# Will this change to a Trainium2 kernel pass its check?

The kernel runs 3 model parts in a row (dino, conformer, roberta) on the 8 cores of one Trainium2 chip. It is written with Tile and Bass and kept as a source tree under src/, which a build step joins into one file. The check builds it, runs it in the instruction-level simulator with the race detector on, and compares the outputs with a reference. The source before the change passes.

## The change

~~~diff
--- a/src/dino/project.py
+++ b/src/dino/project.py
@@ -76,7 +76,7 @@
 def prefetch(k):
     k.enter("project")
     n = k.left("w_gate", 1) + EARLY_PIECES
-    k.stream.burst(n, depth=lambda i: 3 if i < 7 else 4, after=k.chunk_stored)
+    k.stream.burst(n, depth=lambda i: 3 if i < 7 else 2 if i < 12 else 3 if i < 16 else 4, after=k.chunk_stored)
 class ProjectSteps(Steps):
     def __init__(self, k):
         self.k, self.scaled = k, None
--- a/src/roberta/steps.py
+++ b/src/roberta/steps.py
@@ -75,12 +75,11 @@
             "t": lambda: norm.transpose(n),
         }[kind]()
 FIRST = """
-    TA0 cA0@a TA1 cA1 kA0 TA2 cA2@a exp TA3 cA3 kA1 kA2 kA3 KeA0@a KeA1 qA0 qA1 TB0 cB0@a TB1 cB1 qA2 TB2 cB2@a TB3 cB3 qA3
-    QeA0@a QeA1 rt0
-    kB0 kB1 kB2 kB3 KeB0@a KeB1 rt1 rsA rsB qB0 qB1 qB2 qB3 QeB1@a QeB0@a VA0 SA1 MA1 SA0 VB0 VA1 VB1 VB2 mTA1 MA0 mTA0 mcA0
-    SB0 MB0 STA0 PA0 mcA1@a VB3 VA2 VA3 VeA@a STA1 PA1 SB1 VeB PVA0 DA0 mTB0 mcB0 PVA1 RA1 xTA0 xcA0@a STB0 PB0 DA1 RA0
-    xTA1 xcA1 OA10 OA11 uA1@a OA0 OA1 uA0@a MB1 mTB1 mcB1 PVB0 STB1 PB1 DB0 xTB0 xcB0@a z2 PVB1 DB1 aA1
-    RB1 z1 w14 xTB1 xcB1@a OB10 OB11 uB1@a RB0 OB0 OB1 uB0@a aA0 gA@e nA0 gelu tA0 nA1 tA1 eA4@a tA2 eA0 eA6
+    TA0 cA0@a TA1 cA1 kA0 TA2 cA2@a exp TA3 cA3 kA1 kA2 kA3 KeA0 KeA1@a qA0 qA1 TB0 cB0@a TB1 cB1 qA2 TB2 cB2@a TB3 cB3 qA3
+    QeA0 QeA1@a rt0 rt1 kB0 kB1 kB2 kB3 KeB0 KeB1@a VA0 SA0 MA0 SA1 MA1 VB0 VA1 VB1 VA2 mTA0 mcA0@a mTA1 mcA1 VB2
+    STA0 PA0 STA1 VA3 VeA@a PA1 VB3 VeB rsA qB0 qB1 PVA0 DA0 PVA1 DA1 qB2 xTA0 xcA0@a xTA1 xcA1 qB3 QeB0 QeB1@a RA1 RA0
+    rsB SB0 MB0 SB1 MB1 OA10 OA11 uA1@a OA0 OA1 uA0@a mTB0 mTB1 mcB0 mcB1 RB1 RB0 STB0 PB0 STB1 PB1 PVB0 DB0 w14 PVB1 DB1
+    aA1 xTB0 xcB0@a xTB1 xcB1 OB10 OB11 uB1@a OB0 OB1 uB0@a aA0 gA@e nA0 gelu tA0 nA1 tA1 eA4@a tA2 eA0 eA6
     eA1 eA7 eA2 eA3 upA ry eA5@a yA0 yA1 yA2 geA4 geA5 geA6 geA0 geA1 geA7 yA3 geA12 geA8 geA9 geA2 geA3 geA13
     geA10 geA14 geA15 geA11
 """
--- a/src/roberta/traffic.py
+++ b/src/roberta/traffic.py
@@ -32,10 +32,13 @@
     half_a = lambda y: y.rearrange("(t h p) d -> h p t d", t=TEXTS, h=2)[0]
     k.y.landed((("rows", 0, 0, None), 0, half_a))
     k.y.store((0, half_a))
+    first, last = LAST_PARTS
     landing = {ch: ROWS.index((1, ch)) for ch in LAST_PARTS}
     of_text = lambda t, ch: lambda y: y[256 * t + P : 256 * t + 2 * P, col(ch)]
+    of_two = lambda t, ch: lambda y: y.rearrange("(t h p) d -> h p t d", t=TEXTS, h=2)[1][:, t::2, col(ch)]
     k.y.landed(*((("rows", 1, ch, t), landing[ch], of_text(t, ch)) for ch in LAST_PARTS for t in range(TEXTS)))
     k.ex.settle(*k.program.sections.values())
-    for texts, queue in (((1, 3), ENG.Activation), ((0, 2), ENG.SP)):
-        k.y.store(*((landing[ch], of_text(t, ch)) for ch in LAST_PARTS for t in texts), queue=queue)
+    for t, queue in ((1, ENG.Activation), (0, ENG.SP)):
+        parts = of_two(t, first), of_text(t, last), of_text(t + 2, last)
+        k.y.store(*zip((landing[first], landing[last], landing[last]), parts), queue=queue)
 
~~~

## Review

The diff reorders the FIRST step list in src/roberta/steps.py, changes the burst depth in src/dino/project.py and merges stores in src/roberta/traffic.py. Which methods do the letters T, c, K, Q, V, S, M, P, r, O, u and w of FIRST call?

~~~text
$ cat -n src/roberta/steps.py | sed -n '1,80p'
1	from src.common.names import ACTF
2	from src.common.norm import INVERSE_ROOT
3	from src.common.steps import Steps
4	from src.roberta.attention import Attention
5	from src.roberta.ffn import Ffn
6	from src.roberta.norm import Norm
7	from src.roberta.start import input_T, input_T_read, output_rows, rows_times_gain, start_residual
8	TABLES = {"gelu": ACTF.Gelu_apprx_tanh, "root": INVERSE_ROOT}
9	class LayerSteps(Steps):
10	    def __init__(self, k, layer, prev):
11	        self.k, self.layer, self.prev = k, layer, prev
12	        self.att, self.ffn = Attention(k, layer), Ffn(k, layer)
13	        self.norms = {}
14	    def norm(self, site, X):
15	        if (site, X) not in self.norms:
16	            self.norms[site, X] = Norm(self.k, site, self.layer, X)
17	        return self.norms[site, X]
18	    def ffn_side(self):
19	        return self if self.ffn.started or self.prev is None else self.prev
20	    def step(self, kind, X, n, engine):
21	        k, att, ffn, on_act = self.k, self.att, self.ffn, engine == "a"
22	        if kind in TABLES:
23	            return k.nc.scalar.preload_act_table(TABLES[kind])
24	        if kind == "exp":
25	            return k.nc.scalar.preload_act_table_set("natural_log_exp_and_others")
26	        if kind in ("a", "g", "n", "t", "e", "r", "fa", "fz", "fc", "fg", "fn", "ft", "fe", "fr"):
27	            site = int(kind[0] == "f")
28	            owner = self.ffn_side() if site else self
29	            return self.norm_step(owner.norm(site, X), kind[-1], n, on_act, engine)
30	        return {
31	            "w": lambda: k.burst(n, after=k.last_pe),
32	            "z": lambda: k.warm_bank(n),
33	            "T": lambda: input_T(k, X, n),
34	            "c": lambda: input_T_read(k, X, n, on_act),
35	            "k": lambda: att.qk_piece("w_k", X, n),
36	            "q": lambda: att.qk_piece("w_q", X, n),
37	            "rt": lambda: rows_times_gain(k, n),
38	            "rs": lambda: start_residual(k, X),
39	            "ry": lambda: output_rows(k),
40	            "V": lambda: att.v_mm(X, (2 * n, 2 * n + 1)),
41	            "Ve": lambda: att.v_evac(X, on_act),
42	            "K": lambda: att.qk_mm("w_k", X, (n,)),
43	            "Q": lambda: att.qk_mm("w_q", X, (n,)),
44	            "Ke": lambda: att.qk_evac("w_k", X, n, on_act),
45	            "Qe": lambda: att.qk_evac("w_q", X, n, on_act),
46	            "S": lambda: att.scores(X, n),
47	            "M": lambda: att.row_max(X, n),
48	            "mT": lambda: att.max_T(X, n),
49	            "mc": lambda: att.max_T_evac(X, n, on_act),
50	            "ST": lambda: att.probs_mm(X, n),
51	            "P": lambda: att.probs_exp(X, n),
52	            "PV": lambda: att.values(X, n),
53	            "D": lambda: att.divide(X, n),
54	            "xT": lambda: att.mix_T(X, n),
55	            "xc": lambda: att.mix_T_evac(X, n, on_act),
56	            "R": lambda: att.o_residual(X, n),
57	            "O": lambda: att.o_mm(X, n // 10, n % 10),
58	            "u": lambda: att.o_send(X, n, on_act),
59	            "up": lambda: ffn.up_first(X),
60	            "y": lambda: ffn.up_second(X, n),
61	            "ge": lambda: ffn.gelu_four(X, *divmod(n, 4)),
62	            "dn": lambda: ffn.down_mm(X, n // 10, range(4 * (n % 10), 4 * (n % 10) + 4)),
63	            "DN": lambda: ffn.down_both(X, range(4 * n, 4 * n + 4)),
64	            "fu": lambda: self.ffn_side().ffn.down_send(X, n),
65	        }[kind]()
66	    def norm_step(self, norm, kind, n, on_act, engine):
67	        return {
68	            "e": lambda: norm.evacuate(n, on_act),
69	            "r": lambda: norm.residual(self.k.nc.gpsimd if engine == "p" else self.k.nc.vector),
70	            "a": lambda: norm.add(n),
71	            "z": lambda: norm.sum(n),
72	            "c": lambda: norm.count(n),
73	            "g": lambda: norm.aggregate_last() if on_act else norm.aggregate(engine),
74	            "n": lambda: norm.normalize(n),
75	            "t": lambda: norm.transpose(n),
76	        }[kind]()
77	FIRST = """
78	    TA0 cA0@a TA1 cA1 kA0 TA2 cA2@a exp TA3 cA3 kA1 kA2 kA3 KeA0@a KeA1 qA0 qA1 TB0 cB0@a TB1 cB1 qA2 TB2 cB2@a TB3 cB3 qA3
79	    QeA0@a QeA1 rt0
80	    kB0 kB1 kB2 kB3 KeB0@a KeB1 rt1 rsA rsB qB0 qB1 qB2 qB3 QeB1@a QeB0@a VA0 SA1 MA1 SA0 VB0 VA1 VB1 VB2 mTA1 MA0 mTA0 mcA0
~~~

Step letters resolve in src/roberta/steps.py lines 31-58: T and c are input_T and input_T_read, and most of the rest are methods of Attention, imported on line 4; the lines did not show which engines run them. Which PSUM banks and SBUF tiles does scores take?

~~~text
$ cat -n src/roberta/attention.py | sed -n '1,80p'
1	import concourse.bass as bass
2	from src.common.elementwise import add, multiply
3	from src.common.matmul import Sums, accumulate, side_by_side
4	from src.common.names import ACTF, BF16, F32, P
5	from src.common.softmax import highest
6	from src.common.sync import follow, unordered
7	from src.common.turn import copy, repeat, scale_shift
8	from src.roberta.config import COLS, DH, DL, H, KD, KO, T, VP, col, half
9	from src.roberta.traffic import send
10	class Attention:
11	    def __init__(self, k, layer):
12	        self.k, self.layer = k, layer
13	        self.qT = k.at("acts").tile([P, 4, T], BF16, name="qT")
14	        self.kT = k.at("acts").tile([P, 4, T], BF16, name="kT")
15	        self.v = k.v_tiles[layer % 2]
16	        self.ps, self.mT, self.pT, self.mix, self.mixT = {}, {}, {}, {}, {}
17	        self.sums, self.v_evacuated = [Sums(k.nc, COLS) for _ in range(2)], []
18	    def index(self, X, on_act):
19	        if self.layer:
20	            return X
21	        own = self.k.program.index("scalar" if on_act else "vector")
22	        return own.other if X else own.side
23	    def tokens(self, X, on_act):
24	        return half(X) if self.layer else bass.ds(self.index(X, on_act) * P, P)
25	    def v_mm(self, X, kks=range(KD)):
26	        k = self.k
27	        if kks[0] == 0:
28	            self.ps["v", X] = k.bank([P, DL])
29	        x, w = lambda kk: k.x_T[:, kk, half(X)], lambda kk: k.qkv(self.layer, "w_v", kk, slice(0, DL))
30	        k.last_pe = accumulate(k.nc, self.ps["v", X][:], x, w, kks, first=kks[0] == 0, last=kks[-1] == KD - 1)
31	    def v_evac(self, X, on_act):
32	        ps, X = self.ps["v", X], self.index(X, on_act)
33	        v = self.v[:, X : X + 1] if self.layer else self.v[:, bass.ds(X, 1)]
34	        dst = v[:, :, :, 0:DH].rearrange("p o h e -> p (o h) e")
35	        evacuated = copy(self.k.nc, dst, ps[:].rearrange("p (h e) -> p h e", h=H), on_act)
36	        for other in self.v_evacuated:
37	            unordered(self.k.tc, evacuated, other, "the other half")
38	        self.v_evacuated.append(evacuated)
39	        self.k.release(ps)
40	    def chunk(self, name, kk, c):
41	        return self.k.qkv(self.layer, name, kk, slice(P * c, P * (c + 1)))
42	    def qk_mm(self, name, X, chunks=range(4)):
43	        k = self.k
44	        for c in chunks:
45	            g, i = divmod(c, 2)
46	            if i == 0:
47	                self.ps[name, X, g] = k.bank([P, 2, P])
48	            ps = self.ps[name, X, g]
49	            w, x = lambda kk: self.chunk(name, kk, c), lambda kk: k.x_T[:, kk, half(X)]
50	            k.last_pe = accumulate(k.nc, ps[:, i, :], w, x, range(KD))
51	    def qk_piece(self, name, X, q):
52	        k = self.k
53	        if q == 0:
54	            for g in range(2):
55	                self.ps[name, X, g] = k.bank([P, 2, P])
56	        slots = [self.ps[name, X, g][:, i, :] for g in range(2) for i in range(2)]
57	        for kk in (2 * q, 2 * q + 1):
58	            w, x = lambda kk, c: self.chunk(name, kk, c), lambda kk: k.x_T[:, kk, half(X)]
59	            k.last_pe = side_by_side(k.nc, slots, 2, w, x, kk, range(KD))
60	    def qk_evac(self, name, X, g, on_act):
61	        k, ps = self.k, self.ps[name, X, g]
62	        dst, bias = (self.qT, "b_q") if name == "w_q" else (self.kT, "b_k")
63	        cs, qkv, tokens = slice(2 * g, 2 * g + 2), k.params.qkv, self.tokens(X, on_act)
64	        if on_act:
65	            for i in range(2):
66	                c = 2 * g + i
67	                scale_shift(k.nc, dst[:, c, tokens], ps[:, i, :], None, qkv(bias, self.layer, s=c), on_act)
68	        else:
69	            both = repeat(qkv.cols[:, cs, qkv.at[bias] + self.layer], P)
70	            add(k.nc, dst[:, cs, tokens], ps[:], both)
71	        k.release(ps)
72	    def scores(self, X, g):
73	        k = self.k
74	        s = self.ps["s", X, g] = k.bank([P, 2, 2, T], n=2)
75	        for pair in range(2):
76	            for par in range(2):
77	                rows = slice(64 * par, 64 * (par + 1))
78	                c = 2 * g + pair
79	                k.mm(s[:, par, pair, :], self.qT[rows, c, half(X)], self.kT[rows, c, :], True, True)
80	    def row_max(self, X, g):
~~~

In src/roberta/attention.py, lines 67 and 70 write layer 0's qT tokens at the place that line 24 picks by a runtime index from lines 18-22, while scores (line 79) reads qT at half(X). Open hazards: SA0 and SA1 now stand before qB and QeB, so qT may be read unwritten; PSUM banks may be held longer; burst depth; stores. What do row_max, max_T, probs_mm and values read?

~~~text
$ cat -n src/roberta/attention.py | sed -n '80,155p'
80	    def row_max(self, X, g):
81	        s, m = self.ps["s", X, g], self.k.negm_tiles[2 * X + g]
82	        highest(self.k.nc, m[:].rearrange("p (a b) -> p a b", a=2)[:, :, 0:2], s[:], negate=True)
83	        self.k.release(s)
84	    def max_T(self, X, g):
85	        k = self.k
86	        ps = self.ps["mT", X, g] = k.bank([P, P], BF16)
87	        k.transpose(ps[:], k.negm_tiles[2 * X + g][:], k.const.ident[:])
88	    def max_T_evac(self, X, g, on_act):
89	        k, ps = self.k, self.ps["mT", X, g]
90	        t = self.mT[X, g] = k.at("small").tile([P, P], BF16, name="mT", tag="mT")
91	        copy(k.nc, t[:], ps[:], on_act)
92	        k.release(ps)
93	    def probs_mm(self, X, g):
94	        k = self.k
95	        st = self.ps["st", X, g] = k.bank([P, 2, 2, 2, P], n=2)
96	        for pair in range(2):
97	            for par in range(2):
98	                rows = slice(64 * par, 64 * (par + 1))
99	                shift = self.mT[X, g][rows, :].unsqueeze(1).to_broadcast([64, 2, P])
100	                k.mm(st[:, par, pair, :, :], k.sel[rows, pair, :], shift, True, False)
101	            for kc in range(2):
102	                for par in range(2):
103	                    rows = slice(64 * par, 64 * (par + 1))
104	                    c = 2 * g + pair
105	                    k.mm(st[:, par, pair, kc, :], self.kT[rows, c, half(kc)], self.qT[rows, c, half(X)], False, kc == 1)
106	    def probs_exp(self, X, g):
107	        k, st = self.k, self.ps["st", X, g]
108	        p = self.pT[X, g] = k.at("prob").tile([P, 2, 2, 2, P], BF16, name="pT", tag="pT")
109	        flat = lambda t: t[:].rearrange("p a b c q -> p (a b c q)")
110	        k.nc.scalar.activation(flat(p), flat(st), ACTF.Exp, scale=0.125)
111	        k.release(st)
112	    def values(self, X, g):
113	        k = self.k
114	        ps = self.ps["pv", X, g] = k.bank([P, 4, VP])
115	        for i in range(4):
116	            pair, par = divmod(i, 2)
117	            p, v = lambda kc: self.pT[X, g][:, par, pair, kc, :], lambda kc: self.v[:, kc, 4 * g + i, 0 : DH + 1]
118	            for kc in range(2):
119	                k.last_pe = accumulate(k.nc, ps[:, i, 0 : DH + 1], p, v, (kc,), first=kc == 0, last=kc == 1)
120	                while self.v_evacuated:
121	                    follow(k.tc, k.last_pe, self.v_evacuated.pop(), "both halves of the values")
122	    def divide(self, X, g):
123	        k, nc = self.k, self.k.nc
124	        ps = self.ps["pv", X, g]
125	        mix = self.mix[X, g] = k.at("small").tile([P, 256], BF16, name="mix", tag="mix")
126	        rec = k.at("small").tile([P, 4], F32, name="rec", tag="rec")
127	        nc.vector.reciprocal(rec[:], ps[:, :, DH])
128	        multiply(nc, mix[:].rearrange("p (h e) -> p h e", h=4), ps[:, :, 0:DH], repeat(rec[:], DH))
129	        k.release(ps)
130	    def mix_T(self, X, g):
131	        k = self.k
132	        if X not in self.mixT:
133	            self.mixT[X] = k.at("small").tile([P, KO, P], BF16, name="mixT", tag="mixT")
134	        ps = self.ps["xT", X, g] = k.bank([P, 2, P], BF16)
135	        for j in range(2):
136	            k.transpose(ps[:, j, :], self.mix[X, g][:, P * j : P * (j + 1)], k.const.ident[:])
137	    def mix_T_evac(self, X, g, on_act):
138	        k, ps = self.k, self.ps["xT", X, g]
139	        for j in range(2):
140	            bias = k.params.qkv("b_v", self.layer, s=2 * g + j)
141	            scale_shift(k.nc, self.mixT[X][:, 2 * g + j, :], ps[:, j, :], None, bias, on_act)
142	        k.release(ps)
143	    def o_residual(self, X, ch):
144	        k, sums = self.k, self.sums[X]
145	        self.ps["o", X, ch] = k.bank([P, 512])
146	        sums.begin(ch, self.ps["o", X, ch])
147	        k.last_pe = sums.add_rows(ch, k.const.half, k.res[0, X])
148	    def o_mm(self, X, ch, g):
149	        mix, w_o = lambda kk: self.mixT[X][:, kk, :], lambda kk, cols: self.k.o(self.layer, kk, cols)
150	        self.k.last_pe = self.sums[X].add(ch, mix, w_o, range(2 * g, 2 * g + 2), last=g == 1)
151	    def o_send(self, X, ch, on_act=True):
152	        k, ps = self.k, self.ps["o", X, ch]
153	        copy(k.nc, k.u[0, X][:, col(ch)], ps[:], on_act)
154	        k.release(ps)
155	        send(k, 0, X, ch, k.u[0, X])
~~~

In the same file the runtime index of lines 18-22 takes own.side for X = 0 and own.other for X = 1, from k.program.index. Where are side and other set, and from which core number, so that the half that QeA fills on each core can be named?

~~~text
$ grep -rnE '\.side\b|\.other\b|def index|side=|side,|def half|other=' src
src/main.py:57:                beside=lambda rows: conformer_stages.release(conformer, rows),
src/dino/params.py:30:    side = k.program.index("sync").side
src/dino/units.py:44:        self.side = SideJobs(k.program, self.pe, self.dve)
src/dino/units.py:84:            sec.pe.reach(sec.side.stored, sec.v_job[j, h])
src/dino/units.py:128:    side = k.program.index("vector").other if peer else k.program.index("vector").side
src/dino/units.py:137:        out = blocks[:, :, bass.ds(side, 1), :].rearrange("q b o t -> q (b o) t")
src/dino/units.py:139:    sec.side.do(matmuls, store, own_bank is not None)
src/dino/plan.py:96:                start = (side.other if half else side.side) * FH + row
src/dino/plan.py:97:                cols = bass.ds(side.side * width + first, width)
src/dino/attention.py:64:        sec.v_job.update({(t, h): sec.side.n for t in tiles for h in range(h0, h0 + n)})
src/dino/attention.py:66:    return sec.side.in_pieces([lambda first=first: matmuls(first) for first in range(0, KT, step)], store)
src/dino/attention.py:101:        yield from sec.side.in_pieces([turn], store)
src/dino/attention.py:103:        sec.last_v = sec.side.n
src/dino/attention.py:110:            sec.pe.reach(sec.side.stored, swapped)
src/dino/attention.py:120:        swapped, pieces_done = sec.side.n + 1, AHEAD
src/dino/attention.py:144:                while sec.side.open:
src/dino/attention.py:149:                mixA_job = sec.side.n
src/dino/attention.py:174:        finished(sec.side.filled, sec.last_v, k.w_qkv, k.h, k.vec.rows, k.ffn_vec.rows)
src/dino/attention.py:175:        finished(sec.side.stored, sec.last_v, k.vec.cols, k.ffn_vec.cols)
src/dino/attention.py:176:        finished(sec.side.stored, mixA_job, k.mixA)
src/dino/attention.py:177:        finished(sec.side.stored, sec.side.n, k.mixB, k.mix, k.side_ps, k.acc_ps, k.const.ident, k.bias_qkv)
src/dino/attention.py:178:        finished(sec.side.filled, sec.side.n)
src/dino/gate_up.py:46:    k.ex.swap("x2", *((flat(k.x2h[1][:, ours]), lambda side, x2=x2: x2[:, 1 - side, :]) for ours, x2 in residual_runs(k)))
src/dino/gate_up.py:53:        own = x2[:, bass.ds(k.program.index("vector").side, 1), :].rearrange("p o (m t) -> p (o m) t", t=TL)
src/common/rows.py:10:        return self._part(self.layer.program.index("vector").side, cols)
src/common/rows.py:12:        return self._part(self.layer.program.index("vector").other, cols)
src/common/rows.py:13:    def _part(self, side, cols):
src/common/rows.py:14:        return self.parts[:, bass.ds(side, 1), cols].rearrange("p o n -> p (o n)")
src/common/rows.py:16:        part = lambda side: self.parts[:, side, cols]
src/common/program.py:10:        self.side = engine.snap(self.rank % 2)
src/common/program.py:11:        self.other = engine.snap(1 - self.side)
src/common/program.py:27:    def index(self, engine):
src/roberta/config.py:18:def half(X):
src/roberta/layer.py:40:def layers(k, send_input, beside, stores):
src/roberta/start.py:37:    rows = k.scaled_rows[:, bass.ds(index.other if X else index.side, 1), :].rearrange("p o d -> p (o d)")
src/roberta/attention.py:18:    def index(self, X, on_act):
src/roberta/attention.py:22:        return own.other if X else own.side
src/conformer/traffic.py:43:    for side, last, step in ((0, 0, -1), (1, CORES - 1, 1)):
src/conformer/traffic.py:45:        dst = lambda r, side=side, last=last: recv[:, side if r == last else 1 - side, :, :]
src/conformer/traffic.py:46:        edge = lambda r, side=side, last=last: zero if r == last else src[:, side, :, :]
(41 lines in all)
~~~

src/common/program.py lines 10-11 set side to rank % 2 and other to 1 - side; probs_mm (src/roberta/attention.py line 105) also reads qT at half(X). Which input rows do TA and TB place in which half of x_T in layer 0?

~~~text
$ cat -n src/roberta/start.py | sed -n '1,60p'
1	import concourse.bass as bass
2	from src.common.elementwise import add, multiply
3	from src.common.names import BF16, P
4	from src.common.turn import repeat, scale_shift
5	from src.roberta.config import D, DH, VP, feat, half
6	def selector(k):
7	    k.sel = k.at("sel").tile([P, 2, P], BF16, name="sel")
8	    for par in range(2):
9	        rows = slice(64 * par, 64 * (par + 1))
10	        k.nc.vector.tensor_copy(k.sel[rows, :, :], repeat(k.const.ident[rows, 64 * par : 64 * par + 2], P))
11	def start(k):
12	    nc = k.nc
13	    k.burst(22)
14	    k.params.add_raw_rows()
15	    for t in k.v_tiles:
16	        nc.gpsimd.memset(t[:, :, :, DH:VP], 1.0)
17	    for t in k.negm_tiles:
18	        nc.gpsimd.memset(t[:], 0.0)
19	    for site in range(2):
20	        k.params.broadcast_rows(site, 0)
21	    k.warm_bank(5)
22	def input_T(k, X, q):
23	    ps = k.x_ps[X, q] = k.bank([P, 2, P], BF16)
24	    for j in range(2):
25	        k.transpose(ps[:, j, :], k.x_in[:, X, feat(1, 2 * q + j)], k.const.ident[:])
26	def input_T_read(k, X, q, on_act):
27	    for j in range(2):
28	        gain, shift = k.params.of_input(2 * q + j)
29	        scale_shift(k.nc, k.x_T[:, 2 * q + j, half(X)], k.x_ps[X, q][:, j, :], gain, shift, on_act)
30	    k.release(k.x_ps[X, q])
31	def rows_times_gain(k, i):
32	    if i == 0:
33	        k.scaled_rows = k.at("out_rows").tile([P, 2, D], BF16, name="scaled_rows")
34	    multiply(k.nc, k.scaled_rows[:, i, :], k.x_in[:, i, :], k.params.in_gain[:])
35	def start_residual(k, X):
36	    res, index = k.at("res").tile([P, D], BF16, name="res", tag="res"), k.program.index("vector")
37	    rows = k.scaled_rows[:, bass.ds(index.other if X else index.side, 1), :].rearrange("p o d -> p (o d)")
38	    add(k.nc, res[:], rows, k.params.in_shift[:])
39	    k.res[0, X] = res
40	def output_rows(k):
41	    k.out_rows = k.at("out_rows").tile([P, D], BF16, name="out_rows")
42	    add(k.nc, k.out_rows[:], k.scaled_rows[:, 0, :], k.params.in_bias[:])
43	    k.send_input(k.out_rows[:])
~~~

The grep showed src/roberta/config.py line 18 as the definition of half, which scores and probs_mm use for qT, with own.side and own.other coming from src/common/program.py. What slice does half(X) give, and is it fixed at build time or does it depend on the rank?

~~~text
$ cat -n src/roberta/config.py | sed -n '1,40p'
1	from src.common.names import P
2	NL = 3
3	TEXTS = 4
4	T = 256
5	D = 1024
6	H = 8
7	DH = 64
8	DL = H * DH
9	F = 2048
10	KD, KO, KF = D // P, DL // P, F // P
11	VP = 66
12	EPS = 1e-5
13	COLS = [(0, 512), (512, 512), (512, 384), (896, 128), (0, 384), (384, 640)]
14	LAST_PARTS = 4, 5
15	def col(ch):
16	    first, n = COLS[ch]
17	    return slice(first, first + n)
18	def half(X):
19	    return slice(P * X, P * (X + 1))
20	def feat(site, kk):
21	    if site == 0:
22	        return slice(P * kk, P * (kk + 1))
23	    s, j = divmod(kk, 2)
24	    return slice(256 * s + j, 256 * (s + 1), 2)
25	def input_shard_spec():
26	    return {
27	        **dict.fromkeys(("w_q", "w_k", "w_v", "w_up"), (None, None, "hbm")),
28	        **dict.fromkeys(("b_q", "b_k", "b_v", "b_up"), (None, "hbm")),
29	        **dict.fromkeys(("w_o", "w_down"), (None, "hbm", None)),
30	    }
~~~

The grep showed src/roberta/layer.py line 40 as the definition of layers; the step lists of src/roberta/steps.py must be walked by something of that kind. Where does the layer code walk FIRST?

~~~text
$ cat -n src/roberta/layer.py | sed -n '1,75p'
1	from src.common.elementwise import add
2	from src.common.names import BF16, F32, P
3	from src.roberta.config import D, H, KD, NL, T, VP
4	from src.roberta.norm import finish_a, finish_b
5	from src.roberta.params import Params
6	from src.roberta.start import selector, start
7	from src.roberta.steps import ATTENTION, FIRST, LayerSteps
8	from src.roberta.traffic import finish, open_block
9	def _ffn(k, steps, layer):
10	    ffn = steps.ffn
11	    if layer == 0:
12	        for row in ((0, 1), (1, 1), (0, 2), (1, 2)):
13	            k.params.broadcast_rows(*row)
14	        add(k.nc, k.scratch[:], k.scratch[:], k.scratch[:], k.nc.gpsimd)
15	    steps("rA aB0 aB1 gB nB0 nB1" if layer == 0 else "w14 rA aB0 aB1 gB@p nB0 nB1")
16	    steps("DNA0 DNA1 tB0 eB0 eB1 eB2 eB3 tB1 tB2 eB4 eB5 eB6 eB7 DNA2")
17	    ffn.up(1, range(0, 2))
18	    steps("DNA3 fuA0 fuA1 w12 rB" if layer == 0 else "DNA3 fuA0 fuA1 rB")
19	    ffn.up(1, range(2, 4))
20	    if layer:
21	        steps("w6")
22	    ffn.up_pipeline(1, range(4, 9))
23	    steps("faA0 faA1 fgA@p fnA0 fnA1 frA@p")
24	    ffn.up(1, range(9, 10))
25	    ffn.up_pipeline(1, range(10, 15))
26	    ffn.up(1, range(15, 16))
27	    steps("exp dnB0 dnB1 dnB2 dnB3 fuB0 ftA0 feA0 feA1 feA2 feA3 ftA1 ftA2 feA4@a feA5@a feA6@a feA7@a dnB20 dnB21 dnB22 dnB23 fuB2")
28	    steps("dnB30 dnB31 dnB32 dnB33")
29	def _ffn_last(k, steps):
30	    steps("rA aB0 aB1 gB@p nB0 nB1")
31	    steps("dnA0 dnA1 dnA2 dnA3 fuA0 tB0 eB0 eB1 eB2 eB3 tB1 tB2 eB4 eB5 eB6 eB7")
32	    steps("dnA10 dnA11 dnA12 dnA13 fuA1 rB faA0 faA1 fgA@p")
33	    finish_a(k, steps.norm(1, 0))
34	    steps.ffn.up(1, range(0, 1))
35	    steps.ffn.up_pipeline(1, range(1, 15))
36	    steps.ffn.up(1, range(15, 16))
37	    steps("root dnB0 dnB1 dnB2 dnB3 fuB0 dnB20 dnB21 dnB22 dnB23 fuB2 fzB0")
38	    steps("dnB30 dnB31 dnB32 dnB33 fuB3 fcB0 faB2 faB3 fgB@a")
39	    finish_b(k, steps.norm(1, 1))
40	def layers(k, send_input, beside, stores):
41	    k.send_input, steps = send_input, None
42	    for layer in range(NL):
43	        steps = LayerSteps(k, layer, steps)
44	        if layer == 0:
45	            start(k)
46	            steps(FIRST)
47	            beside(k.out_rows[:])
48	            k.enter("first")
49	        else:
50	            if layer == 1:
51	                k.enter("rest")
52	            k.banks.reorder()
53	            after_B, after_A, warm = ("w18", "w18", "z2") if layer == 1 else ("w16", "w12", "z3")
54	            steps(ATTENTION.format(after_A=after_A, after_B=after_B, warm=warm))
55	        if layer == NL - 1:
56	            stores()
57	        if layer < NL - 1:
58	            _ffn(k, steps, layer)
59	        else:
60	            _ffn_last(k, steps)
61	def prefetch(k, after):
62	    k.params = Params(k)
63	    k.params.load(k.nc.gpsimd)
64	    k.scratch = k.at("vectors").tile([P, 1], F32, name="scratch")
65	    k.nc.vector.memset(k.scratch[:], 0.0)
66	    selector(k)
67	    k.burst_to("w_v", 0, 0, depth=2, after=after)
68	def begin(k, x_in, there, landings):
69	    k.enter("begin")
70	    k.x_in = x_in
71	    k.stream.hold(there)
72	    k.x_T, k.y_T = (k.at("xT").tile([P, KD, T], BF16, name=n) for n in ("x_T", "y_T"))
73	    k.v_tiles = [k.at("v").tile([P, 2, H, VP], BF16, name=f"v{i}") for i in range(2)]
74	    k.negm_tiles = [k.at("negm").tile([P, P], BF16, name=f"negm{i}") for i in range(4)]
75	    for X in range(2):
~~~

src/roberta/start.py line 29 puts x_in[:, X] into x_T at the fixed half(X) and lines 36-37 fetch the rows of A by index.side, so x_in likely holds the own rows first; half is fixed. Where is the acts area behind qT and kT set, and who else lies in acts?

~~~text
$ grep -rnE 'acts|x_in\b|qT|kT\b' src
src/roberta/layer.py:68:def begin(k, x_in, there, landings):
src/roberta/layer.py:70:    k.x_in = x_in
src/roberta/start.py:25:        k.transpose(ps[:, j, :], k.x_in[:, X, feat(1, 2 * q + j)], k.const.ident[:])
src/roberta/start.py:34:    multiply(k.nc, k.scaled_rows[:, i, :], k.x_in[:, i, :], k.params.in_gain[:])
src/roberta/plan.py:25:    ("acts", 85600, 12288, "begin", "rest"),
src/roberta/attention.py:13:        self.qT = k.at("acts").tile([P, 4, T], BF16, name="qT")
src/roberta/attention.py:14:        self.kT = k.at("acts").tile([P, 4, T], BF16, name="kT")
src/roberta/attention.py:62:        dst, bias = (self.qT, "b_q") if name == "w_q" else (self.kT, "b_k")
src/roberta/attention.py:79:                k.mm(s[:, par, pair, :], self.qT[rows, c, half(X)], self.kT[rows, c, :], True, True)
src/roberta/attention.py:105:                    k.mm(st[:, par, pair, kc, :], self.kT[rows, c, half(kc)], self.qT[rows, c, half(X)], False, kc == 1)
src/roberta/ffn.py:16:            self.hT = self.k.at("acts").tile([P, KF, T], BF16, name="hT")
~~~

src/roberta/plan.py line 25 places acts at 85600, size 12288, from begin; src/roberta/attention.py line 62 is the place where qT is chosen as a destination, and lines 79 and 105 read it. The row order of x_in did not show. What lies around acts in the plan, and which sections and bank counts does it set?

~~~text
$ cat -n src/roberta/plan.py | sed -n '1,60p'
1	from src.common.arena import Banks, bank_rows, rows
2	from src.common.exchange import Block
3	from src.common.names import P
4	from src.common.program import Layer
5	from src.common.stream import Load, k_tiles
6	from src.roberta.config import D, DL, F, KD, LAST_PARTS, NL, TEXTS
7	SLAB = 8192
8	STAGES = ("roberta.begin", "roberta.first", "roberta.rest")
9	REGIONS = rows(
10	    "roberta",
11	    ("slabs0", 175936, 4 * SLAB, "conformer.mlp2", "rest"),
12	    ("slabs1", 114784, 6 * SLAB, "conformer.mlp2", "rest"),
13	    ("slabs2", 28256, 4 * SLAB, "begin", "rest"),
14	    ("vectors", 2560, 1280, "conformer.mlp2", "rest"),
15	    ("xT", 3840, 8192, "begin", "rest"),
16	    ("res", 12032, 6144, "begin", "rest", 3),
17	    ("small", 18176, 4416, "begin", "rest", 2),
18	    ("prob", 22592, 4096, "begin", "rest", 2),
19	    ("sel", 26688, 512, "conformer.mlp2", "rest"),
20	    ("negm", 173184, 1024, "begin", "rest"),
21	    ("in_rows", 71264, 3 * 2048, "conformer.mlp2", "begin"),
22	    ("out_rows", 77408, 3 * 2048, "begin", "begin"),
23	    ("rows0", 61024, 4 * 2048, "begin", "rest"),
24	    ("rows", 69216, 8 * 2048, "first", "rest"),
25	    ("acts", 85600, 12288, "begin", "rest"),
26	    ("recv", 97888, 8192, "begin", "rest"),
27	    ("zn", 106080, 4096, "begin", "rest", 2),
28	    ("z", 110176, 4096, "begin", "rest", 2),
29	    ("v", 163936, 4224, "begin", "rest"),
30	    ("u", 208704, 4096, "begin", "rest"),
31	)
32	BANKS = bank_rows("roberta", ("any", 0, 8, "begin", "rest"))
33	ARRIVALS = [(site, half, ch) for site in range(2) for half in range(2) for ch in range(2)] + [(1, 1, 3)]
34	DONES = [(half, ch) for half in range(2) for ch in range(2)] + [(1, 3)]
35	ROWS = [(0, 0), *((1, ch) for ch in LAST_PARTS)]
36	ROW_SEMS = [("rows", X, ch, text) for X, ch in ROWS for text in (range(TEXTS) if X else (None,))]
37	BLOCK = Block(*ARRIVALS, *DONES, *ROW_SEMS, "rows_sent", "out")
38	RING = [(f"roberta.slabs{j}", i * SLAB) for j, n in enumerate((4, 6, 4)) for i in range(n)]
39	USES = {"w_k": 64, "w_q": 64, "w_v": 16, "w_o": 16, "w_up": 64, "w_down": 16}
40	class Roberta(Layer):
41	    def __init__(self, *args):
42	        super().__init__(*args, landings=len(ROWS))
43	        self.u, self.res, self.fin, self.x_ps = {}, {}, {}, {}
44	        self.banks = Banks(self.at("any"))
45	        self.bank, self.release = self.banks.take, self.banks.release
46	        self.last_pe = None
47	    def mm(self, out, lhsT, rhs, start, stop, **kwargs):
48	        self.last_pe = self.nc.tensor.matmul(out, lhsT=lhsT, rhs=rhs, start=start, stop=stop, **kwargs)
49	        return self.last_pe
50	    def transpose(self, out, in_, identity):
51	        self.last_pe = self.nc.tensor.transpose(out, in_, identity)
52	        return self.last_pe
53	    def warm_bank(self, n):
54	        ps = self.bank([P, 512])
55	        self.last_pe = self.warm(ps[:], n)
56	        self.release(ps)
57	    def burst(self, quarters, **how):
58	        self.stream.go(self.stream.amount(quarters), **how)
59	    def qkv(self, layer, name, kk, cols):
60	        return self.weight(name, layer, 0, piece=kk // 2)[:, kk, cols]
~~~

acts lies at 85600 with 12288 bytes on line 25 of src/roberta/plan.py, from roberta.begin to rest; it holds qT, kT and later hT, and lines 32 and 44-45 give eight banks by Banks. The row order of x_in is still open. What does src/main.py pass to roberta's begin as x_in?

~~~text
$ cat -n src/main.py | sed -n '20,80p'
20	        "dino": dino_config.input_shard_spec(),
21	        "conformer": conformer_config.input_shard_spec(),
22	        "roberta": roberta_config.input_shard_spec(),
23	    }
24	    return {f"{layer}_{name}": axes for layer, spec in specs.items() for name, axes in spec.items()}
25	def tile_stack_dino_conformer_roberta_b_kernel(tc, ins, outs):
26	    with contextlib.ExitStack() as stack:
27	        program = Program(tc, ins, outs, stack, STAGES, PLAN, BLOCKS)
28	        dino = Layer(program, "dino", outs[0])
29	        conformer = conformer_plan.Conformer(program, "conformer", outs[1])
30	        roberta = roberta_plan.Roberta(program, "roberta", outs[2])
31	        roberta.ins |= {"g_in": conformer.ins["g_out"], "b_in": conformer.ins["b_out"]}
32	        dino.feed(dino_plan.loads(dino))
33	        conformer.feed(conformer_plan.loads(conformer))
34	        roberta.feed(roberta_plan.loads(roberta))
35	        got_all = dino_stages.attention(dino)
36	        dino_stages.mlp(dino, got_all)
37	        dino.enter("down")
38	        moments = conformer_stages.first_moments(conformer)
39	        down = dino_stages.down(dino, moments.count)
40	        program.const.more()
41	        conformer_stages.prefetch(conformer, after=dino.last_hidden)
42	        with tc.manual_schedule():
43	            conformer_stages.mlp_1(
44	                conformer, dino.out_rows[0].rows[:], moments, lambda bank, row_turn: LastChunk(down, bank, row_turn),
45	                release=lambda: dino_stages.release(dino),
46	            )
47	            conformer_stages.attention(conformer)
48	            conformer_stages.convolution(conformer)
49	            conformer_stages.mlp_2(
50	                conformer, ahead=lambda after: roberta_stages.prefetch(roberta, after),
51	                rows=lambda: roberta.params.input_rows(), columns=lambda bank: roberta.params.turn(bank),
52	            )
53	        roberta_stages.begin(roberta, conformer.x_next, conformer.x_there, conformer.y.landings)
54	        with tc.manual_schedule():
55	            roberta_stages.layers(
56	                roberta, send_input=lambda rows: conformer_stages.send_rows(conformer, rows),
57	                beside=lambda rows: conformer_stages.release(conformer, rows),
58	                stores=lambda: (dino.y.store_halves(), conformer.y.store_halves()),
59	            )
60	        roberta_stages.finish(roberta)
61	        program.exchange.close()
~~~

src/main.py line 53 passes conformer.x_next as x_in, and lines 54-59 run the steps inside tc.manual_schedule, likely keeping their order; the region plan before roberta did not show there. Which rows go into index 0 and 1 of x_next, and which conformer region lies over bytes 85600 to 97888?

~~~text
$ grep -rnE 'x_next|x_there|^    \("[a-z_A-Z0-9]+", (6|7|8|9)[0-9]{4},' src/conformer
src/conformer/traffic.py:21:    c.x_next = c.arena.region("handover.x").tile([P, 2, D], BF16, name="x_next")
src/conformer/traffic.py:22:    c.ex.open(LATE_BLOCK, *c.halo_recv, c.x_next, *landings, *c.h2[1:], *c.part2.values())
src/conformer/layer.py:97:    nc, (own, theirs) = c.nc, (c.x_next[:, i, :] for i in range(2))
src/conformer/layer.py:104:        c.x_there = c.ex.arrives(f"next{sem}", theirs[:, groups[0][0] : sum(groups[-1])])
src/conformer/layer.py:109:    c.ex.leaves("next_sent", c.x_next[:], stop=True)
src/conformer/plan.py:23:    ("vectors", 61024, 4096, "dino.down", "mlp2"),
src/conformer/plan.py:24:    ("part", 65120, 3 * TILE, "dino.down", "mlp2"),
src/conformer/plan.py:25:    ("mlp1", 93920, 12288, "mlp1", "mlp1"),
src/conformer/plan.py:26:    ("v", 93920, WEIGHT, "attention", "attention"),
src/conformer/plan.py:27:    ("conv", 93920, 8320, "conv", "conv"),
src/conformer/plan.py:28:    ("mlp2", 81248, 18432, "mlp2", "mlp2"),
~~~

src/conformer/layer.py line 97 names x_next[:, 0] own and x_next[:, 1] theirs, and src/conformer/plan.py line 28 puts mlp2 at 81248 with 18432 bytes over acts; the qT hazard likely fires on odd ranks. Still open are burst depth and the merged stores: how do burst, go and store use depth and the destinations?

~~~text
$ grep -rnE 'def (burst|go|landed|store|store_halves|settle|hold|amount)\(|depth|dma_start\(|\.landed\(|\.store\(' src/common
src/common/stream.py:33:    def amount(self, quarters):
src/common/stream.py:60:    def hold(self, inst):
src/common/stream.py:62:    def go(self, n, depth=None, after=None, reason="leave room for instructions and exchanges"):
src/common/stream.py:64:            dma = self.tc.nc.sync.dma_start(**self._next())
src/common/stream.py:65:            room = depth(i) if callable(depth) else depth
src/common/stream.py:74:    def burst(self, n, depth, after=None):
src/common/stream.py:82:                room = depth(i) if callable(depth) else depth
src/common/stream.py:86:                self.tc.nc.sync.dma_start(**how).then_inc(ends[i][0].sem, 16)
src/common/stream.py:96:                self.tc.nc.sync.dma_start(out=dst, in_=src).then_inc(ring, 16)
src/common/rows.py:32:    def landed(self, *arrivals):
src/common/rows.py:38:    def store(self, *parts, in_turn=False, queue=ENG.SP):
src/common/rows.py:44:                    dma = engine.dma_start(out=part(self.out), in_=part(self.landings[landing]))
src/common/rows.py:47:    def store_halves(self):
src/common/rows.py:49:        self.store((0, lambda ap: ap[:, 0:n]), (0, lambda ap: ap[:, n : 2 * n]), in_turn=True)
src/common/columns.py:21:            engine.dma_start(out=dst, in_=src)
src/common/columns.py:31:    def store(self):
src/common/columns.py:35:        return self.store()
src/common/columns.py:63:        self.layer.nc.gpsimd.dma_start(out=dst, in_=src.flatten().unsqueeze(0), accum_op=accum_op)
src/common/exchange.py:66:    def settle(self, *sections):
~~~

The grep showed burst and go taking depth per item in src/common/stream.py (lines 65 and 82) and store building one dma_start per part in src/common/rows.py line 44; neither body was read, so both hazards stay open. Does the check stop on the read of qT by SA0 on an odd rank?

## Verdict

1. The change moves SA0, SA1 and STA0, STA1 of layer 0 ahead of qB0-qB3, QeB0 and QeB1; it also changes a burst depth and merges row stores.
2. x_next holds own rows at 0 and theirs at 1 (src/conformer/layer.py:97). input_T_read puts row block X into x_T's half(X) (start.py:29), so QeA evacuates the own rows. attention.py:67 and 70 write them to qT at side * 128 (the place picked by lines 18-24 and 63), QeB at other * 128; side is rank % 2 (program.py:10).
3. Scores and probs_mm read qT at the fixed half(X) (attention.py:79, 105; config.py:18-19). On odd ranks half 0 is therefore QeB's. The old list ran QeB1 and QeB0 before SA1 and SA0, and kT was complete too. The new list keeps kT complete through KeB, but SA0 reads qT half 0 before QeB writes it.
4. Those bytes lie in acts at 85600 (roberta plan.py:25), inside conformer's mlp2 from 81248 to 99680 (81248 + 18432, conformer plan.py:28), so they are likely another tensor's.
5. PSUM: row_max and the evacuations release banks (attention.py:83, 92, 111, 129); the order of Banks.take was not read. It stays open, as do burst depth and the store queues, weighed as likely harmless.
6. The largest risk is step 3: bad read on odd ranks.

Forecast: bad read.

## The check

~~~text
tile_stack_dino_conformer_roberta_b.py: 49 modules, 3641 lines
E   concourse.bass_interp.WorkerFailure: Worker process crashed during simulation: 2 (exit code 1), 4 (exit code 1), 6 (exit code 1)
E   Worker 2 raised RuntimeError: Attempt to read data for sbuf tensor qT_16861 (id: 421) accessed memory that's potentially conflicting with
E     - f2_hid2_15029 (debug: Some(OpDebugInfo(OpDebugInfoData { op_name: None, tensorizer_id: None, filename: Some("tile_stack_dino_conformer_roberta_b.py"), lineno: Some(58), bass_funcname: Some("common_arena__Region.tile"), kernel_name: Some("test_tile_stack_dino_conformer_roberta_b:timed_kernel"), 
E    [len(self.mem_ids) = 612]
E   caused by RuntimeError: in instruction I-29195: OpDebugInfo(OpDebugInfoData { op_name: None, tensorizer_id: None, filename: Some("tile_stack_dino_conformer_roberta_b.py"), lineno: Some(2920), bass_funcname: Some("roberta_plan__Roberta.mm"), kernel_name: Some("test_tile_stack_dino_conformer_roberta_b:timed_kernel"), 
E   (The other workers' errors are in this exception's `raised`, and on stderr.)
1 failed
~~~

## Finding the cause

Yes: workers 2, 4 and 6, so cores 1, 3 and 5, crashed, and the printed error, worker 2's, is a read of qT whose bytes conflict with f2_hid2, in roberta_plan's mm. Which exceptions and core numbers does check.log hold besides these, and is any even core among them?

~~~text
$ grep -rnE 'Worker [0-9]+ raised|RuntimeError|Worker process crashed|RaceCondition|SemaphoreRace|accessed memory' check.log
17:RuntimeError: in instruction I-29195: OpDebugInfo(OpDebugInfoData { op_name: None, tensorizer_id: None, filename: Some("tile_stack_dino_conformer_roberta_b.py"), lineno: Some(2920), bass_funcname: Some("roberta_plan__Roberta.mm"), kernel_name: Some("test_tile_stack_dino_conformer_r
33:RuntimeError: Attempt to read data for sbuf tensor qT_16861 (id: 421) accessed memory that's potentially conflicting with
37:RuntimeError: in instruction I-29195: OpDebugInfo(OpDebugInfoData { op_name: None, tensorizer_id: None, filename: Some("tile_stack_dino_conformer_roberta_b.py"), lineno: Some(2920), bass_funcname: Some("roberta_plan__Roberta.mm"), kernel_name: Some("test_tile_stack_dino_conformer_r
53:RuntimeError: Attempt to read data for sbuf tensor qT_16861 (id: 421) accessed memory that's potentially conflicting with
57:RuntimeError: in instruction I-29195: OpDebugInfo(OpDebugInfoData { op_name: None, tensorizer_id: None, filename: Some("tile_stack_dino_conformer_roberta_b.py"), lineno: Some(2920), bass_funcname: Some("roberta_plan__Roberta.mm"), kernel_name: Some("test_tile_stack_dino_conformer_r
73:RuntimeError: Attempt to read data for sbuf tensor qT_16861 (id: 421) accessed memory that's potentially conflicting with
89:E   concourse.bass_interp.WorkerFailure: Worker process crashed during simulation: 2 (exit code 1), 4 (exit code 1), 6 (exit code 1)
90:E   Worker 2 raised RuntimeError: Attempt to read data for sbuf tensor qT_16861 (id: 421) accessed memory that's potentially conflicting with
93:E   caused by RuntimeError: in instruction I-29195: OpDebugInfo(OpDebugInfoData { op_name: None, tensorizer_id: None, filename: Some("tile_stack_dino_conformer_roberta_b.py"), lineno: Some(2920), bass_funcname: Some("roberta_plan__Roberta.mm"), kernel_name: Some("test_tile_stack_di
~~~

The conflict is the bad read of qT in layer 0, and a cure would move the qB and QeB steps back before SA0. How do Banks.take, release and reorder choose banks, and does n=2 need neighbouring ones?

~~~text
$ grep -rnE 'def |class |bank|free|order' src/common/arena.py
5:class Row:
13:def rows(layer, *table):
16:def bank_rows(layer, *table):
19:def bytes_of(shape, dtype):
22:class Region:
23:    def __init__(self, arena, row):
26:    def tile(self, shape, dtype, name, bufs=None, tag=None, at=None):
42:class Arena:
43:    def __init__(self, tc, stack, stages, plan):
50:        self.psum = stack.enter_context(tc.psum_pool(name="banks", bufs=1))
51:    def span(self, row):
53:    def check_plan(self, table, room):
63:    def enter(self, stage):
66:    def check_stage(self, row):
69:    def region(self, name):
73:class Banks:
74:    def __init__(self, region):
76:        self.free = list(range(8))
78:    def take(self, shape, dtype=F32, n=1):
79:        starts = [b for b in self.free if n == 1 or (b % 2 == 0 and b + 1 in self.free)]
80:        first = min(starts, key=lambda b: max(self.free.index(b + i) for i in range(n)))
82:            self.free.remove(first + i)
86:    def release(self, t):
87:        self.free.extend(self.held.pop(id(t))[1])
88:    def reorder(self):
90:        self.free.sort(key=lambda b: (b // 2 != held // 2, b))
~~~

The FIRST list as changed is now the text in src/roberta/steps.py. What are its exact lines now?

~~~text
$ cat -n src/roberta/steps.py | sed -n '77,105p'
77	FIRST = """
78	    TA0 cA0@a TA1 cA1 kA0 TA2 cA2@a exp TA3 cA3 kA1 kA2 kA3 KeA0 KeA1@a qA0 qA1 TB0 cB0@a TB1 cB1 qA2 TB2 cB2@a TB3 cB3 qA3
79	    QeA0 QeA1@a rt0 rt1 kB0 kB1 kB2 kB3 KeB0 KeB1@a VA0 SA0 MA0 SA1 MA1 VB0 VA1 VB1 VA2 mTA0 mcA0@a mTA1 mcA1 VB2
80	    STA0 PA0 STA1 VA3 VeA@a PA1 VB3 VeB rsA qB0 qB1 PVA0 DA0 PVA1 DA1 qB2 xTA0 xcA0@a xTA1 xcA1 qB3 QeB0 QeB1@a RA1 RA0
81	    rsB SB0 MB0 SB1 MB1 OA10 OA11 uA1@a OA0 OA1 uA0@a mTB0 mTB1 mcB0 mcB1 RB1 RB0 STB0 PB0 STB1 PB1 PVB0 DB0 w14 PVB1 DB1
82	    aA1 xTB0 xcB0@a xTB1 xcB1 OB10 OB11 uB1@a OB0 OB1 uB0@a aA0 gA@e nA0 gelu tA0 nA1 tA1 eA4@a tA2 eA0 eA6
83	    eA1 eA7 eA2 eA3 upA ry eA5@a yA0 yA1 yA2 geA4 geA5 geA6 geA0 geA1 geA7 yA3 geA12 geA8 geA9 geA2 geA3 geA13
84	    geA10 geA14 geA15 geA11
85	"""
86	ATTENTION = """
87	    fuB3 VA0 QA2 {after_B} QA0 KA2 VA1 KA0 VA2 QA1 KA1 QA3 QeA0@a faB0 faB2 faB3 fgB@e fnB0 ftB0 fnB1 VA3 ftB1 feB4@a
88	    KA3 ftB2 frB@p feB5@a KeA1@a feB0 feB1 VB0 feB2 feB3 feB6 feB7 KB2 KB3 VeA KB0 KB1 QeA1 KeB1 VB1 SA1 KeA0@a
89	    KeB0@a MA1 SA0 MA0 VB2 RA0 QB0 QB1 QeB0@a VB3 VeB@a mTA1 mTA0 mcA0 mcA1@a SB0 MB0 STA0 PA0 STA1 PA1 QB2 mTB0
90	    mcB0 PVA0 DA0 QB3 QeB1@a PVA1 DA1 xTA0 xcA0@a STB0 PB0 SB1 xTA1 xcA1 OA0 RA1 OA1 uA0@a OA10 OA11 uA1@a MB1
91	    mTB1 mcB1 PVB0 DB0 STB1 PB1 aA0 {after_A} RB1 xTB0 xcB0@a z1 PVB1 DB1 {warm} xTB1 xcB1@a RB0 aA1 gA@e nA0 nA1
92	    OB10 OB11 uB1@a gelu OB0 OB1 tA0 tA1 tA2 eA0 uB0 eA1 eA6 eA2 eA7 eA4@a eA5@a eA3 upA yA0 geA0 geA1 geA2 geA3
93	    yA1 geA4 yA2 geA8 geA9 geA5 geA10 yA3 geA11 geA6 geA7 geA12 geA13 geA14 geA15
94	"""
~~~

check.log's workers are 2, 4 and 6 alone, no even core, and Banks.take (src/common/arena.py lines 78-82) draws pairs from a free list fixed at the build. Lines 79-80 of src/roberta/steps.py hold SA0 and the qB and QeB steps. Does reorder or take refuse any list of free banks that a moved qB group would leave?

~~~text
$ cat -n src/common/arena.py | sed -n '22,92p'
22	class Region:
23	    def __init__(self, arena, row):
24	        self.arena, self.row = arena, row
25	        self.used, self.slots, self.turns = 0, {}, {}
26	    def tile(self, shape, dtype, name, bufs=None, tag=None, at=None):
27	        self.arena.check_stage(self.row)
28	        size = bytes_of(shape, dtype)
29	        tag, bufs, room = tag or name, bufs or self.row.bufs, max(size, BANK) if self.row.psum else size
30	        if at is not None or tag not in self.slots:
31	            first = self.used if at is None else at
32	            self.slots[tag] = (self.row.first + first, room, bufs)
33	            self.used = max(self.used, first + room * bufs)
34	        offset, room, bufs = self.slots[tag]
35	        assert self.used <= self.row.size, f"{self.row.region}: {self.used} of {self.row.size} bytes used at {name}"
36	        assert size <= room, f"{self.row.region}: {name} is larger than its slot"
37	        if self.row.psum:
38	            turns = {} if bufs == 1 else {"tag": f"{self.row.region}.{tag}", "bufs": bufs}
39	            return self.arena.psum.tile(shape, dtype, name=name, offset=offset, **turns)
40	        n = self.turns[tag] = self.turns.get(tag, -1) + 1
41	        return self.arena.sbuf.tile(shape, dtype, name=name, offset=offset + n % bufs * room)
42	class Arena:
43	    def __init__(self, tc, stack, stages, plan):
44	        self.stages, self.now, self.regions = stages, 0, {}
45	        self.rows = {row.region: row for row in plan}
46	        assert len(self.rows) == len(plan), "two regions of one name"
47	        self.check_plan([row for row in plan if not row.psum], tc.nc.sbuf_bytes_remaining - 32)
48	        self.check_plan([row for row in plan if row.psum], 8 * BANK)
49	        self.sbuf = stack.enter_context(tc.sbuf_pool(name="arena", bufs=1))
50	        self.psum = stack.enter_context(tc.psum_pool(name="banks", bufs=1))
51	    def span(self, row):
52	        return self.stages.index(row.since), self.stages.index(row.until)
53	    def check_plan(self, table, room):
54	        table.sort(key=lambda row: row.first)
55	        for i, row in enumerate(table):
56	            a, b = self.span(row)
57	            assert row.first % 32 == 0 and row.first + row.size <= room, f"{row.region} does not fit"
58	            assert a <= b, row.region
59	            for other in table[i + 1 :]:
60	                a2, b2 = self.span(other)
61	                meet = other.first < row.first + row.size and a2 <= b and a <= b2
62	                assert not meet, f"{row.region} and {other.region} meet at byte {other.first}"
63	    def enter(self, stage):
64	        assert self.stages.index(stage) >= self.now, stage
65	        self.now = self.stages.index(stage)
66	    def check_stage(self, row):
67	        a, b = self.span(row)
68	        assert a <= self.now <= b, f"{row.region} is asked for a tile in {self.stages[self.now]}"
69	    def region(self, name):
70	        if name not in self.regions:
71	            self.regions[name] = Region(self, self.rows[name])
72	        return self.regions[name]
73	class Banks:
74	    def __init__(self, region):
75	        self.region = region
76	        self.free = list(range(8))
77	        self.held = {}
78	    def take(self, shape, dtype=F32, n=1):
79	        starts = [b for b in self.free if n == 1 or (b % 2 == 0 and b + 1 in self.free)]
80	        first = min(starts, key=lambda b: max(self.free.index(b + i) for i in range(n)))
81	        for i in range(n):
82	            self.free.remove(first + i)
83	        t = self.region.tile(shape, dtype, name=f"b{first}", at=first * BANK)
84	        self.held[id(t)] = (t, range(first, first + n))
85	        return t
86	    def release(self, t):
87	        self.free.extend(self.held.pop(id(t))[1])
88	    def reorder(self):
89	        ((_, (held,)),) = self.held.values()
90	        self.free.sort(key=lambda b: (b // 2 != held // 2, b))
~~~

The grep on src/common showed one dma_start per part at line 44 of rows.py, in store, and the change now hands store a three-dimensional part from of_two. How do landed and store take their parts, and is any part or landing shape there tied to the old number of stores?

~~~text
$ cat -n src/common/rows.py | sed -n '14,52p'
14	        return self.parts[:, bass.ds(side, 1), cols].rearrange("p o n -> p (o n)")
15	    def to_peer(self, cols, src=None):
16	        part = lambda side: self.parts[:, side, cols]
17	        return part, src if src is not None else part
18	    def both(self, cols):
19	        return self.parts[:, :, cols]
20	def halves(rows):
21	    return rows.rearrange("p (h n) -> p h n", h=2)
22	def whole(ap):
23	    return ap
24	class Rows:
25	    def __init__(self, exchange, name, out, landings=1):
26	        self.ex, self.name, self.out = exchange, name, out[:, :]
27	        dram = exchange.tc.nc.dram_tensor
28	        self.landings = [dram(f"{name}_landing{i}", list(out.shape), BF16)[:, :] for i in range(landings)]
29	    def send(self, sem, sent, *pieces, landing=0):
30	        to = lambda at: lambda rank: at(self.landings[landing], rank)
31	        self.ex.post(*(Send(0, to(at), src, sem, sent) for at, src in pieces))
32	    def landed(self, *arrivals):
33	        arrivals = [(sem, part(self.landings[landing]), self.ex.expected(sem, 0)) for sem, landing, part in arrivals]
34	        for _, rank in arms(self.ex.tc, ENG.Pool):
35	            if rank == 0:
36	                for sem, ap, n in arrivals:
37	                    self.ex.cc.wait_inc(self.ex.sems[sem], n, acquire=[ap])
38	    def store(self, *parts, in_turn=False, queue=ENG.SP):
39	        tc, group = self.ex.tc, f"{self.name}_stores"
40	        engine = {ENG.SP: tc.nc.sync, ENG.Activation: tc.nc.scalar}[queue]
41	        for _, rank in arms(tc, *((queue,) if queue == ENG.SP else (queue, ENG.SP))):
42	            if rank == 0:
43	                for landing, part in parts:
44	                    dma = engine.dma_start(out=part(self.out), in_=part(self.landings[landing]))
45	                    if not in_turn:
46	                        apart(tc, dma, group, "rows or columns of their own")
47	    def store_halves(self):
48	        n = self.out.shape[1] // 2
49	        self.store((0, lambda ap: ap[:, 0:n]), (0, lambda ap: ap[:, n : 2 * n]), in_turn=True)
~~~

The depth of dino's burst is read at line 82 of src/common/stream.py, and w14 of FIRST goes through go. How do go and burst order each load behind the slab's earlier readers, and what must hold for the load place in the step list?

~~~text
$ cat -n src/common/stream.py | sed -n '28,100p'
28	            assert load.key not in self.loads, load.key
29	            self.loads[load.key] = load
30	            self.queue.extend((load, i) for i in range(len(load.pieces)))
31	    def left(self, key):
32	        return max((i for i, (load, _) in enumerate(self.queue) if load.key == key), default=-1) + 1
33	    def amount(self, quarters):
34	        n = 0
35	        while quarters > 0:
36	            load, _ = self.queue[n]
37	            quarters -= prod(load.shape) * 2 // len(load.pieces) >> 18
38	            n += 1
39	        return n
40	    def use(self, key, piece=None):
41	        load = self.loads[key]
42	        assert load.issued > (len(load.pieces) - 1 if piece is None else piece), f"{key} is used before its issue"
43	        if load.uses:
44	            load.uses -= 1
45	        return load.tile
46	    def tile(self, key):
47	        return self.loads[key].tile
48	    def _next(self):
49	        load, i = self.queue.popleft()
50	        if i == 0:
51	            old = self.holds.get(load.place)
52	            assert old is None or not old.uses, f"{load.key} comes before {old.key} has been used up"
53	            self.holds[load.place] = load
54	            region, at = load.place
55	            name = "_".join(str(part) for part in load.key)
56	            load.tile = self.arena.region(region).tile(load.shape, BF16, name=name, at=at)
57	        load.issued = i + 1
58	        part, src = load.pieces[i]
59	        return dict(out=part(load.tile), in_=src() if callable(src) else src)
60	    def hold(self, inst):
61	        self.held = inst
62	    def go(self, n, depth=None, after=None, reason="leave room for instructions and exchanges"):
63	        for i in range(n):
64	            dma = self.tc.nc.sync.dma_start(**self._next())
65	            room = depth(i) if callable(depth) else depth
66	            if room and len(self.sent) >= room:
67	                follow(self.tc, dma, self.sent[-room], reason)
68	            for first in (after, self.held):
69	                if first is not None and (room is None or i < room or first is self.held):
70	                    follow(self.tc, dma, first, reason)
71	            self.sent.append(dma)
72	    def go_to(self, key, **how):
73	        self.go(self.left(key), **how)
74	    def burst(self, n, depth, after=None):
75	        pieces = [(self.queue[0][0], self._next()) for _ in range(n)]
76	        ends = [(self.ring[i % self.SEMS], 16 * (i // self.SEMS + 1)) for i in range(n)]
77	        last = {(load.key, sem): count for (load, _), (sem, count) in zip(pieces, ends)}
78	        done = {(sem.sem, count): [self.tile(key)] for (key, sem), count in last.items()}
79	        with self.tc.tile_critical(done=done) as self.sections["stream"]:
80	            waits = Waits(self.tc.nc.sync)
81	            for i, (_, how) in enumerate(pieces):
82	                room = depth(i) if callable(depth) else depth
83	                for earlier in (i - room, i - self.SEMS):
84	                    if earlier >= 0:
85	                        waits.reach(*ends[earlier])
86	                self.tc.nc.sync.dma_start(**how).then_inc(ends[i][0].sem, 16)
87	        for earlier in (after, self.held):
88	            if earlier is not None:
89	                self.tc.add_manual_dep(self.sections["stream"], earlier.ins.name, SYNC, reason="leave room for exchanges")
90	    def burst_to(self, key, **how):
91	        self.burst(self.left(key), **how)
92	    def aside(self, copies, *tiles):
93	        ring = self.ring[0].sem
94	        with self.tc.tile_critical(done={(ring, 16 * len(copies)): [*tiles]}):
95	            for dst, src in copies:
96	                self.tc.nc.sync.dma_start(out=dst, in_=src).then_inc(ring, 16)
~~~

arena.py line 89 unpacks one held bank and take's min has no case for an empty list; rows.py line 44 sends any part whole; stream.py lines 51-52 assert that the load held before at the same place has no uses left, and w14 need not move. Which takes in src/roberta ask for two neighbouring banks, so that the moved qB group can be checked against them?

~~~text
$ grep -rnE 'bank\(|n=2|release\(' src/roberta
src/roberta/norm.py:39:        self.ps[kks[-1]] = bank = k.bank([P, len(kks), P], BF16)
src/roberta/norm.py:44:            self.k.release(self.ps.pop(kk))
src/roberta/start.py:21:    k.warm_bank(5)
src/roberta/start.py:23:    ps = k.x_ps[X, q] = k.bank([P, 2, P], BF16)
src/roberta/start.py:30:    k.release(k.x_ps[X, q])
src/roberta/plan.py:53:    def warm_bank(self, n):
src/roberta/plan.py:54:        ps = self.bank([P, 512])
src/roberta/plan.py:56:        self.release(ps)
src/roberta/steps.py:32:            "z": lambda: k.warm_bank(n),
src/roberta/attention.py:28:            self.ps["v", X] = k.bank([P, DL])
src/roberta/attention.py:39:        self.k.release(ps)
src/roberta/attention.py:47:                self.ps[name, X, g] = k.bank([P, 2, P])
src/roberta/attention.py:55:                self.ps[name, X, g] = k.bank([P, 2, P])
src/roberta/attention.py:71:        k.release(ps)
src/roberta/attention.py:74:        s = self.ps["s", X, g] = k.bank([P, 2, 2, T], n=2)
src/roberta/attention.py:83:        self.k.release(s)
src/roberta/attention.py:86:        ps = self.ps["mT", X, g] = k.bank([P, P], BF16)
src/roberta/attention.py:92:        k.release(ps)
src/roberta/attention.py:95:        st = self.ps["st", X, g] = k.bank([P, 2, 2, 2, P], n=2)
src/roberta/attention.py:111:        k.release(st)
src/roberta/attention.py:114:        ps = self.ps["pv", X, g] = k.bank([P, 4, VP])
src/roberta/attention.py:129:        k.release(ps)
src/roberta/attention.py:134:        ps = self.ps["xT", X, g] = k.bank([P, 2, P], BF16)
src/roberta/attention.py:142:        k.release(ps)
src/roberta/attention.py:145:        self.ps["o", X, ch] = k.bank([P, 512])
src/roberta/attention.py:154:        k.release(ps)
src/roberta/ffn.py:21:            self.ps["up", X, b] = k.bank([P, 4, P])
src/roberta/ffn.py:39:            k.release(ps)
src/roberta/ffn.py:46:            ps = k.bank([P, P])
src/roberta/ffn.py:49:            k.release(ps)
src/roberta/ffn.py:52:        ps = [k.bank([P, P]) for _ in range(nb)]
src/roberta/ffn.py:57:        fill, empty = lambda c: self._sum(bank(c), X, c), lambda c: self._gelu(X, c, bank(c))
src/roberta/ffn.py:60:            k.release(t)
src/roberta/ffn.py:64:            self.ps[X, ch] = k.bank([P, COLS[ch][1]])
src/roberta/ffn.py:75:        k.release(ps)
~~~

In src/roberta, attention.py lines 74 and 95 alone ask for n=2. Before SA0 in the patched list one single bank (V of A) is held, and before STA0 two (V of A and B), so a free pair remains. Does the check pass with the qB group ahead of SA0?

The message names qT: worker 2's read in Roberta.mm finds bytes last written as f2_hid2; workers 4 and 6 raise the same, so cores 1, 3 and 5, where rank % 2 is 1 (src/common/program.py line 10). There x_next[:, 0], the own rows, belongs at half 1: QeA writes qT at side * 128 (src/roberta/attention.py lines 18-24, 63), and QeB writes half 0. scores reads the fixed half(X), line 79. The changed FIRST, src/roberta/steps.py lines 79-80, puts SA0, SA1, STA0 and STA1 before qB0-qB3, QeB0 and QeB1, which the old list ran ahead of SA1 and SA0. So on odd cores half 0 of qT is still old memory when SA0 reads it. On odd cores SA0 reads the chunks of half 0 that QeB0 writes, and SA1 those that QeB1 writes.

~~~diff
--- a/src/roberta/steps.py
+++ b/src/roberta/steps.py
@@ -76,8 +76,8 @@
         }[kind]()
 FIRST = """
     TA0 cA0@a TA1 cA1 kA0 TA2 cA2@a exp TA3 cA3 kA1 kA2 kA3 KeA0 KeA1@a qA0 qA1 TB0 cB0@a TB1 cB1 qA2 TB2 cB2@a TB3 cB3 qA3
-    QeA0 QeA1@a rt0 rt1 kB0 kB1 kB2 kB3 KeB0 KeB1@a VA0 SA0 MA0 SA1 MA1 VB0 VA1 VB1 VA2 mTA0 mcA0@a mTA1 mcA1 VB2
-    STA0 PA0 STA1 VA3 VeA@a PA1 VB3 VeB rsA qB0 qB1 PVA0 DA0 PVA1 DA1 qB2 xTA0 xcA0@a xTA1 xcA1 qB3 QeB0 QeB1@a RA1 RA0
+    QeA0 QeA1@a rt0 rt1 kB0 kB1 kB2 kB3 KeB0 KeB1@a qB0 qB1 qB2 qB3 QeB0 QeB1@a VA0 SA0 MA0 SA1 MA1 VB0 VA1 VB1 VA2 mTA0 mcA0@a mTA1 mcA1 VB2
+    STA0 PA0 STA1 VA3 VeA@a PA1 VB3 VeB rsA PVA0 DA0 PVA1 DA1 xTA0 xcA0@a xTA1 xcA1 RA1 RA0
     rsB SB0 MB0 SB1 MB1 OA10 OA11 uA1@a OA0 OA1 uA0@a mTB0 mTB1 mcB0 mcB1 RB1 RB0 STB0 PB0 STB1 PB1 PVB0 DB0 w14 PVB1 DB1
     aA1 xTB0 xcB0@a xTB1 xcB1 OB10 OB11 uB1@a OB0 OB1 uB0@a aA0 gA@e nA0 gelu tA0 nA1 tA1 eA4@a tA2 eA0 eA6
     eA1 eA7 eA2 eA3 upA ry eA5@a yA0 yA1 yA2 geA4 geA5 geA6 geA0 geA1 geA7 yA3 geA12 geA8 geA9 geA2 geA3 geA13
~~~

The read of qT in SA0 should find both halves written on every core, and the build should find a pair of banks for each n=2 take. The check likely passes; the dino burst depths and the merged row stores, which stay as changed, are the parts a later failure would most likely come from.

~~~text
tile_stack_dino_conformer_roberta_b.py: 49 modules, 3641 lines
Relative error of output 0 in the simulator: 2.994e-03
Relative error of output 1 in the simulator: 5.297e-03
Relative error of output 2 in the simulator: 7.209e-03
1 passed
~~~

## Why

In layer 0, qk_evac (src/roberta/attention.py, lines 18-24 and 60-71) writes QeA's queries into qT at side * 128 and QeB's at other * 128, with side equal to rank % 2, while scores (line 79) reads qT at the fixed half(X). On odd ranks QeB therefore fills half 0, yet the changed FIRST placed SA0 ahead of QeB0. Workers 2, 4 and 6 (cores 1, 3 and 5) crashed; worker 2's message gives a read of qT in Roberta.mm whose bytes conflicted with f2_hid2. Moving qB0-qB3, QeB0 and QeB1 together before SA0 passed; that run separates neither QeB0 from QeB1 nor scores from probs_mm. In these runs, the list issuing layer 0's scores of A ahead of the B query evacuations failed on a qT read, and the two lists issuing those evacuations first passed.

Read before the verdict: src/roberta/steps.py:1-80, src/roberta/attention.py:1-80, src/roberta/attention.py:80-155, src/roberta/start.py:1-60, src/roberta/config.py:1-40, src/roberta/layer.py:1-75, src/roberta/plan.py:1-60, src/main.py:20-80.
